# Will this change to a Trainium2 kernel pass its check?

The kernel runs 3 model parts in a row (persimmon, moonl, qwen317) on the 8 cores of one Trainium2 chip. It is written with Tile and Bass and kept as a source tree under src/, which a build step joins into one file. The check builds it, runs it in the instruction-level simulator with the race detector on, and compares the outputs with a reference. The source before the change passes.

## The change

~~~diff
--- a/src/ending.py
+++ b/src/ending.py
@@ -16,6 +16,8 @@
             with job.section():
                 copies, _ = mlp.down(job, t, out, banks, gate_up.ready)
                 job.result([out], copies)
+                if t == 4:
+                    middle.release(job)
             if t == 4:
                 x.stack_rows(m.recv5[:, :WIDTH], out[112:128, :WIDTH])
             x.scatter(getattr(m, f"recv{t}")[:, :WIDTH], out[:, :WIDTH])
@@ -41,10 +43,11 @@
     x.gather(m.group2[:], own[:])
     x.stack_rows(m.splits[:].rearrange("p j n -> p (j n)"), m.split_rows[16:32].rearrange("p j n -> p (j n)"))
     pages = persimmon_tail.pages(job)
+    down(4)
     x.to_first(pages[:2])
     with job.tc.If(job.rank < 1):
         x.store(job.outs[0], pages[:2], range(2))
-    down(4, 0, 1)
+    down(0, 1)
     with job.section():
         gate_up.blocks(2, range(2))
         copies = enter.pick(job, m.recv5, m.splits, banks)
@@ -65,12 +68,12 @@
         finish.clear(job, [read])
         scored = attend.scores(job, m.banks[6], flip_bank)
         softened = attend.soften(job, m.banks[6], scored)
-        tail.rows_out(job, 1, m.ring(5, 7))
-        tail.rows_out(job, 0, m.ring(5, 7))
+        mixed = attend.values(job, m.banks[7], flip_bank, softened)
+        tail.rows_out(job, 1, m.ring(0, 2))
+        tail.rows_out(job, 0, m.ring(0, 2))
     x.to_first(tail.pages(job, range(5)))
     with job.section():
-        mixed = attend.values(job, m.banks[7], flip_bank, softened)
-        finish.product(job, mixed, m.banks[0])
+        finish.product(job, mixed, m.banks[5])
     x.gather(m.partials3[:], m.y3[:].rearrange("p (k c) -> p k c", k=1))
     with job.tc.If(job.rank < 1):
         x.store(job.outs[1], tail.pages(job, range(5)), range(5))
--- a/src/handover.py
+++ b/src/handover.py
@@ -17,9 +17,13 @@
             if t == 3:
                 project.widen_angles(job)
                 attention.silence_copy(job)
+            wait = job.up_ready, *job.wdn_marks
             if t == 4:
+                copies, _ = mlp.down(job, t, out, banks, wait, range(2))
                 normed = norm_entry(job, 0)
-            copies, _ = mlp.down(job, t, out, banks, (job.up_ready, *job.wdn_marks))
+                copies += mlp.down(job, t, out, banks, wait, range(2, 4))[0]
+            else:
+                copies, _ = mlp.down(job, t, out, banks, wait)
             job.result([out], copies)
         x.scatter(getattr(m, f"recv{t}")[:], out[:])
     with job.section():
--- a/src/moonl/middle.py
+++ b/src/moonl/middle.py
@@ -49,4 +49,7 @@
     low = job.V.tick(dve.tensor_tensor(m.split_rows[:, 1, :], m.res21[:], m.split_rows[:, 0, :], Op.subtract))
     job.tail_marks[1] = [*job.tail_marks[1], low]
     job.result([m.split_rows], [low])
+def release(job):
+    job.touch(job.mem.split_rows)
+    hold(job.pool, job.G.tick(job.pool.memset(job.mem.split_rows[:, 0, :1], 0.0)))
 
--- a/src/persimmon/program.py
+++ b/src/persimmon/program.py
@@ -62,19 +62,18 @@
         rows = tile(3)
     x.scatter(received[3][:], rows[:])
     with job.section():
-        measured = measure(0, 3, marks)
+        rooted = middle.root(job, 0, measure(0, 3, marks))
         first = sums(1, 0, 5)
         advance(steps, 1)
-        rooted = middle.root(job, 0, measured)
+        normed = middle.norm_rows(job, 0, rooted)
         second = sums(1, 1, 4)
-        measure(1, 0, first)
-        advance(steps, 1)
-        normed = middle.norm_rows(job, 0, rooted)
-        third = sums(1, 2, 5)
         advance(steps, 1)
         own0 = middle.flip(job, 0, normed, m.banks[0:2])
     x.gather(m.gathered0[:], own0[:])
     with job.section():
+        measure(1, 0, first)
+        third = sums(1, 2, 5)
+        advance(steps, 1)
         measure(1, 1, second)
         fourth = sums(1, 3, 4)
         measure(1, 2, third)
~~~

## Review

The diff rewrites several sections of src/ending.py: down(4) moves before x.to_first, a release of split_rows enters the t == 4 section, and attend.values moves to an earlier section. What order of sections, exchanges and banks does the old src/ending.py set?

~~~text
$ cat -n src/ending.py | sed -n '1,80p'
1	from src.moonl import middle, mlp, tail
2	from src.moonl.config import HIDDEN_BLOCKS, WIDTH
3	from src.persimmon import tail as persimmon_tail
4	from src.qwen317 import attend, enter, finish, prepare, project
5	from src.qwen317 import plan as qwen317_plan
6	def fillers(job):
7	    job.key_marks = [None] * 8
8	    return [lambda bank, pair=pair: prepare.flip_keys(job, pair, bank) for pair in range(8)]
9	def run(job, projected, attended, left):
10	    m, x = job.mem, job.exchange
11	    banks, sum_banks, flip_bank = m.ring(0, 1, 2, 3), m.ring(6, 7), m.banks[4]
12	    gate_up = mlp.GateUp(job)
13	    def down(*tiles):
14	        for t in tiles:
15	            out = job.send_rows()
16	            with job.section():
17	                copies, _ = mlp.down(job, t, out, banks, gate_up.ready)
18	                job.result([out], copies)
19	            if t == 4:
20	                x.stack_rows(m.recv5[:, :WIDTH], out[112:128, :WIDTH])
21	            x.scatter(getattr(m, f"recv{t}")[:, :WIDTH], out[:, :WIDTH])
22	    with job.section():
23	        normed = middle.norm_rows(job, middle.sum_rows(job, 1, sum_banks))
24	        for i, fill in enumerate(left):
25	            fill(m.banks[2 + i % 2])
26	        gate_up.blocks(0, range(1))
27	        own = middle.flip(job, 1, normed, m.banks[4:6])
28	        middle.split_tokens(job, normed)
29	    x.gather(m.group1[:], own[:])
30	    with job.section():
31	        gate_up.blocks(0, range(1, 3))
32	        normed = middle.norm_rows(job, middle.sum_rows(job, 2, sum_banks))
33	        gated = gate_up.blocks(0, range(3, HIDDEN_BLOCKS))
34	        job.result([m.group0], [gated])
35	        gated = gate_up.blocks(1, range(HIDDEN_BLOCKS))
36	        job.result([m.group1], [gated])
37	        own = middle.flip(job, 2, normed, m.banks[4:6])
38	        enter.selections(job)
39	        prepare.tables(job)
40	        qwen317_plan.load_weights(job, [projected])
41	    x.gather(m.group2[:], own[:])
42	    x.stack_rows(m.splits[:].rearrange("p j n -> p (j n)"), m.split_rows[16:32].rearrange("p j n -> p (j n)"))
43	    pages = persimmon_tail.pages(job)
44	    x.to_first(pages[:2])
45	    with job.tc.If(job.rank < 1):
46	        x.store(job.outs[0], pages[:2], range(2))
47	    down(4, 0, 1)
48	    with job.section():
49	        gate_up.blocks(2, range(2))
50	        copies = enter.pick(job, m.recv5, m.splits, banks)
51	    x.to_first(pages[2:])
52	    with job.section():
53	        prepare.clear(job, [attended])
54	        gate_up.blocks(2, range(2, 3))
55	        enter.flip(job, copies, flip_bank)
56	        gated = gate_up.blocks(2, range(3, HIDDEN_BLOCKS))
57	        job.result([m.group2], [gated])
58	        enter.measure(job, copies)
59	        read = project.project(job, m.banks[5])
60	        qwen317_plan.load_values(job, [gated])
61	    with job.tc.If(job.rank < 1):
62	        x.store(job.outs[0], pages[2:], range(2, 6))
63	    down(2, 3)
64	    with job.section():
65	        finish.clear(job, [read])
66	        scored = attend.scores(job, m.banks[6], flip_bank)
67	        softened = attend.soften(job, m.banks[6], scored)
68	        tail.rows_out(job, 1, m.ring(5, 7))
69	        tail.rows_out(job, 0, m.ring(5, 7))
70	    x.to_first(tail.pages(job, range(5)))
71	    with job.section():
72	        mixed = attend.values(job, m.banks[7], flip_bank, softened)
73	        finish.product(job, mixed, m.banks[0])
74	    x.gather(m.partials3[:], m.y3[:].rearrange("p (k c) -> p k c", k=1))
75	    with job.tc.If(job.rank < 1):
76	        x.store(job.outs[1], tail.pages(job, range(5)), range(5))
77	    with job.section():
78	        finish.tokens(job, m.banks[6])
79	        finish.total(job, m.partials3, m.banks[6])
80	    with job.tc.If(job.rank < 1):
~~~

src/ending.py lines 41 to 47 show the old order: stack_rows from split_rows, to_first, store, then down(4, 0, 1). The diff adds release after split_tokens in src/moonl/middle.py. What do norm_rows and split_tokens do there, and which waits do they use?

~~~text
$ cat -n src/moonl/middle.py | sed -n '1,60p'
1	from concourse import mybir
2	from src.common.flip import flip_rows
3	from src.common.fold import fold
4	from src.common.norms import inverse_root
5	from src.common.order import hold
6	from src.common.tables import column
7	from src.moonl import enter
8	from src.moonl.config import BLOCKS, EPS, WIDTH
9	Op, Act = mybir.AluOpType, mybir.ActivationFunctionType
10	PIECES = (((0, (0, 1), slice(0, 32)),), ((1, (1,), slice(0, 32)),), ((1, (0,), slice(0, 16)), (0, (2,), slice(32, 48))))
11	FLIPPED = ((32, slice(None)), (32, slice(1, 2)), (48, slice(0, 3, 2)))
12	def sum_rows(job, group, banks):
13	    m, summed = job.mem, []
14	    for half, tiles, part in PIECES[group]:
15	        x, res = getattr(m, f"rows{half}"), getattr(m, f"res2{half}")
16	        received = [getattr(m, f"recv{3 * half + j}") for j in tiles]
17	        job.touch(x, res)
18	        hold(job.dve, *job.tail_marks[half])
19	        places = [(j, r[:, :WIDTH]) for j, r in zip(tiles, received)]
20	        marks, read = fold(job, places, part.stop, range(WIDTH // 512), banks, x, res, None, part.start)
21	        job.result(received, [read])
22	        if group == 2:
23	            square = enter.mean_square(job, part, res, marks)
24	        else:
25	            measured = enter.measure(job, part, res, marks, m.middle_normed)
26	        summed.append((part, res))
27	    if group == 2:
28	        both = m.room3[:48, :]
29	        measured = inverse_root(job, both[:, 1:2], both[:, 0:1], 1.0, EPS, square)
30	    return [(*each, measured) for each in summed]
31	def norm_rows(job, summed):
32	    job.touch(*(res for _, res, _ in summed))
33	    return [enter.scale(job, part, res, measured, job.mem.middle_normed) for part, res, measured in summed]
34	def flip(job, group, normed, banks):
35	    m, (rows, keep) = job.mem, FLIPPED[group]
36	    out = getattr(m, f"owngroup{group}")
37	    job.touch(m.middle_normed, m.vec_cols)
38	    block = lambda k: m.middle_normed[:rows, 128 * k : 128 * k + 128]
39	    gain = lambda k: column(job, "moonl_g_m", k)
40	    marks, job.normed2_read = flip_rows(job, block, rows, BLOCKS, banks, out, gain, None, normed, keep)
41	    job.result([out], marks)
42	    return out
43	def split_tokens(job, summed):
44	    m, act, dve = job.mem, job.act, job.dve
45	    job.touch(m.res21)
46	    hold(act, *summed)
47	    high = job.A.tick(act.activation(m.split_rows[:, 0, :], m.res21[:], Act.Copy))
48	    hold(dve, high)
49	    low = job.V.tick(dve.tensor_tensor(m.split_rows[:, 1, :], m.res21[:], m.split_rows[:, 0, :], Op.subtract))
50	    job.tail_marks[1] = [*job.tail_marks[1], low]
51	    job.result([m.split_rows], [low])
~~~

The diff names split_rows, y3, recv5, splits, partials3, m.ring, job.result and job.touch. Where in src/ are these tiles and calls defined and used?

~~~text
$ grep -rnE 'split_rows|recv5|\.splits|def ring|def result|def touch|def send_rows|def section|send_rows|tail_marks|def measure|middle\.(root|norm_rows)|\"y3|partials3' src
src/ending.py:15:            out = job.send_rows()
src/ending.py:20:                x.stack_rows(m.recv5[:, :WIDTH], out[112:128, :WIDTH])
src/ending.py:23:        normed = middle.norm_rows(job, middle.sum_rows(job, 1, sum_banks))
src/ending.py:32:        normed = middle.norm_rows(job, middle.sum_rows(job, 2, sum_banks))
src/ending.py:42:    x.stack_rows(m.splits[:].rearrange("p j n -> p (j n)"), m.split_rows[16:32].rearrange("p j n -> p (j n)"))
src/ending.py:50:        copies = enter.pick(job, m.recv5, m.splits, banks)
src/ending.py:74:    x.gather(m.partials3[:], m.y3[:].rearrange("p (k c) -> p k c", k=1))
src/ending.py:79:        finish.total(job, m.partials3, m.banks[6])
src/handover.py:9:    job.tail_marks[half] = tail.rows_out(job, HALVES[half], m.ring(6, 7))[-1:]
src/handover.py:11:    return enter.norm(job, slice(0, rows(half)), own, job.tail_marks[half], m.entry_normed)
src/handover.py:15:        out = job.send_rows()
src/handover.py:30:    m, x, out = job.mem, job.exchange, job.send_rows()
src/handover.py:45:    x.scatter(m.recv5[:], out[:])
src/handover.py:57:    job.tail_marks, job.normed2_read, job.latn_read = [None, None], None, None
src/handover.py:61:    steps = units.tiles(ORDER, job.send_rows)
src/qwen317/plan.py:26:    put("partials3", (128, 8, 1, 256), BF16, 33792, (11, 11))
src/qwen317/plan.py:28:    put("y3", (128, 256), BF16, 177152, (11, 11))
src/qwen317/enter.py:49:def measure(job, copies):
src/moonl/plan.py:61:    put("split_rows", (32, 2, 1536), BF16, 173056, (9, 9))
src/moonl/enter.py:19:def measure(job, part, src, wait, normed):
src/moonl/middle.py:18:        hold(job.dve, *job.tail_marks[half])
src/moonl/middle.py:47:    high = job.A.tick(act.activation(m.split_rows[:, 0, :], m.res21[:], Act.Copy))
src/moonl/middle.py:49:    low = job.V.tick(dve.tensor_tensor(m.split_rows[:, 1, :], m.res21[:], m.split_rows[:, 0, :], Op.subtract))
src/moonl/middle.py:50:    job.tail_marks[1] = [*job.tail_marks[1], low]
src/moonl/middle.py:51:    job.result([m.split_rows], [low])
src/moonl/program.py:35:        own = middle.flip(job, 0, middle.norm_rows(job, summed), m.banks[0:2])
src/schedule.py:13:    buffers = [m.gathered0, m.gathered1, m.gathered2, m.tokens0, m.tokens1, m.latent0, m.latent1, m.partials3]
src/schedule.py:15:    buffers += m.numbered("group", range(3)) + [m.splits]
src/common/arena.py:34:    def ring(self, *numbers):
src/common/job.py:24:    def section(self):
src/common/job.py:32:    def send_rows(self):
src/common/job.py:35:    def touch(self, *tensors):
src/common/job.py:40:    def result(self, tensors, marks):
src/persimmon/opening.py:59:    def measure(self, t):
src/persimmon/middle.py:32:def measure(job, group, marks, chunks):
src/persimmon/program.py:18:        steps = attention.begin(job).tiles(range(6), job.send_rows)
src/persimmon/program.py:45:    def measure(group, n, marks):
src/persimmon/program.py:68:        rooted = middle.root(job, 0, measured)
src/persimmon/program.py:72:        normed = middle.norm_rows(job, 0, rooted)
src/persimmon/program.py:84:        rooted = middle.root(job, 1, measure(1, 3, fourth))
(43 lines in all)
~~~

The middle.py and grep lines show split_tokens writing split_rows and src/common/job.py lines 24 to 40 defining section, send_rows, touch and result. What does each of these do to order readers and writers?

~~~text
$ cat -n src/common/job.py | sed -n '1,70p'
1	from contextlib import contextmanager
2	from src.common.arena import Arena
3	from src.common.exchange import Exchange
4	from src.common.order import Clock, hold
5	from src.common.stream import Stream
6	class Job:
7	    def __init__(self, tc, ins, outs):
8	        self.tc, self.nc, self.ins, self.outs = tc, tc.nc, ins, outs
9	        nc = tc.nc
10	        self.pe, self.dve, self.act, self.pool, self.sp = nc.tensor, nc.vector, nc.scalar, nc.gpsimd, nc.sync
11	        self.P, self.V, self.A, self.G = (Clock(tc, f"{n}_count") for n in ("pe", "dve", "act", "pool"))
12	        self.mem = Arena(nc)
13	        self.early, self.late = tc.alloc_semaphore("section_open"), tc.alloc_semaphore("section_result")
14	        self.stream = Stream(self, depth=12)
15	        self.exchange = Exchange(self)
16	        self.rank_on_act, self._rank = self.act.partition_id(), None
17	        self.done, self.results, self.sends = None, [], 0
18	    @property
19	    def rank(self):
20	        if self._rank is None:
21	            self._rank = self.sp.partition_id()
22	        return self._rank
23	    @contextmanager
24	    def section(self):
25	        self.done, self.results = {(self.early, 1): [], (self.late, 1): []}, []
26	        with self.tc.tile_critical(done=self.done):
27	            self.pe.nop().then_inc(self.early, 1)
28	            yield
29	            hold(self.pool, *self.results)
30	            self.pool.nop().then_inc(self.late, 1)
31	        self.done = None
32	    def send_rows(self):
33	        self.sends = self.sends % 3 + 1
34	        return getattr(self.mem, f"send{self.sends - 1}")
35	    def touch(self, *tensors):
36	        listed = self.done[self.early, 1]
37	        for t in tensors:
38	            if all(t.name != x.name for x in listed):
39	                listed.append(t[:])
40	    def result(self, tensors, marks):
41	        self.done[self.late, 1] += [t[:] for t in tensors]
42	        self.results += marks
~~~

src/ending.py calls x.stack_rows, x.scatter, x.to_first, x.store and x.gather, and the diff reorders some of them against compute. Which queues, semaphores and waits does src/common/exchange.py set for them?

~~~text
$ cat -n src/common/exchange.py | sed -n '1,80p'
1	from contextlib import contextmanager
2	from concourse import mybir
3	from concourse.replica_groups import get_cc_xor_peer_info
4	CORES = 8
5	ALL = [list(range(CORES))]
6	class Exchange:
7	    def __init__(self, job):
8	        self.job, self.call, self.used = job, None, 0
9	    @contextmanager
10	    def block(self, buffers, sends):
11	        with self.job.tc.collective(replica_groups=ALL, sems=sends, shared_outs=buffers) as self.call:
12	            self.used = 0
13	            yield
14	    def send(self, dst, src, **pattern):
15	        sem = self.call.sems[self.used]
16	        self.used += 1
17	        count = self.call.remote_dma_broadcast_einops(dst, src, remote_sem=sem, **pattern)
18	        self.call.wait_inc(sem, count, acquire=[dst])
19	    def scatter(self, dst, src):
20	        self.send(dst, src, rearrange="R (S i) n -> S (R i) n")
21	    def gather(self, dst, src):
22	        self.send(dst, src, repeat="R p k i -> S p R k i")
23	    def stack_rows(self, dst, src):
24	        self.send(dst, src, repeat="R p n -> S (R p) n")
25	    def to_first(self, pages):
26	        sem = self.call.sems[self.used]
27	        self.used += 1
28	        for arm in self.job.tc.SwitchCoreId([mybir.EngineType.Pool], n=128):
29	            rank = arm.logical % CORES
30	            first = arm.logical - rank
31	            if rank:
32	                peer = get_cc_xor_peer_info(arm.logical, rank)
33	                to = dict(pid=peer.peer_pid, routing_id=peer.peer_routing_id, dma_engine_mask=peer.peer_dma_mask)
34	                for page, rows in pages:
35	                    self.call.remote_dma(page[16 * rank : 16 * rank + 16, :], rows, remote_sem=sem, **to)
36	            else:
37	                masks = [get_cc_xor_peer_info(first + r, r).peer_dma_mask for r in range(1, CORES)]
38	                count = len(pages) * sum(m.bit_count() for m in masks)
39	                self.call.wait_inc(sem, count, acquire=[page[:] for page, _ in pages])
40	    def store(self, out, pages, tiles):
41	        for t, (page, rows) in zip(tiles, pages):
42	            self.job.sp.dma_start(out[128 * t : 128 * t + 16, :], rows)
43	            self.job.sp.dma_start(out[128 * t + 16 : 128 * t + 128, :], page[16:, :])
~~~

The grep printed src/moonl/plan.py line 61, which puts split_rows at 173056. Which tiles of the plan share those bytes, and in which stages do they live?

~~~text
$ cat -n src/moonl/plan.py | sed -n '1,80p'
1	import concourse.bass as bass
2	import numpy as np
3	from src.common import attend
4	from src.common.arena import BF16, F32
5	EIGHT, FOUR = ("core_a", "core_b", "hbm"), ("core_a", "core_b")
6	SHARDS = {
7	    "moonl_w_q": (None, FOUR),
8	    "moonl_w_lift": (None, FOUR),
9	    "moonl_w_o": (FOUR, None),
10	    "moonl_w_gate": (None, EIGHT),
11	    "moonl_w_up": (None, EIGHT),
12	    "moonl_w_down": (EIGHT, None),
13	}
14	VECTORS = [f"moonl_{n}" for n in ("g_a", "g_c", "g_m")]
15	def place(mem):
16	    put = mem.place
17	    put("tokens0", (128, 8, 12, 48), BF16, 24576, (5, 7))
18	    put("tokens1", (128, 8, 12, 32), BF16, 33792, (5, 7))
19	    put("group0", (128, 8, 12, 32), BF16, 24576, (8, 9))
20	    put("group1", (128, 8, 12, 16), BF16, 30720, (8, 9))
21	    put("group2", (128, 8, 12, 32), BF16, 33792, (8, 9))
22	    put("latent0", (128, 8, 4, 48), BF16, 39936, (5, 7))
23	    put("latent1", (128, 8, 4, 32), BF16, 43008, (5, 7))
24	    put("v2", (128, 5, 256), BF16, 45056, (7, 8))
25	    put("krT", (128, 5, 128), BF16, 47616, (7, 8))
26	    put("wq2", (128, 12, 384), BF16, 49152, (4, 7))
27	    put("wkv", (128, 12, 448), BF16, 58368, (4, 7))
28	    put("wlift", (128, 3, 512), BF16, 69120, (4, 7))
29	    put("wgu", (128, 12, 1024), BF16, 73728, (5, 9))
30	    put("wo2", (128, 2, 1536), BF16, 98304, (5, 8))
31	    put("wdn2", (128, 4, 1536), BF16, 139264, (7, 10))
32	    put("qnT", (128, 2, 5, 128), BF16, 151552, (7, 8))
33	    put("knT", (128, 2, 5, 128), BF16, 154112, (7, 8))
34	    put("hid2T", (128, 4, 5, 128), BF16, 151552, (9, 10))
35	    put("res20", (48, 1536), F32, 156672, (8, 11))
36	    put("res21", (32, 1536), F32, 164864, (8, 11))
37	    attend.place(mem, "m_", 173056, (8, 8))
38	    put("own0", (128, 12, 48), BF16, 193536, (5, 7))
39	    put("ownlat0", (128, 4, 48), BF16, 194688, (5, 7))
40	    put("own1", (128, 12, 32), BF16, 195072, (5, 7))
41	    put("ownlat1", (128, 4, 32), BF16, 195840, (5, 7))
42	    put("owngroup0", (128, 12, 32), BF16, 193536, (8, 10))
43	    put("owngroup1", (128, 12, 16), BF16, 194304, (8, 10))
44	    put("owngroup2", (128, 12, 32), BF16, 194688, (8, 10))
45	    put("entry_normed", (48, 1536), BF16, 156672, (6, 7))
46	    put("middle_normed", (48, 1536), BF16, 130048, (8, 9))
47	    put("lat32", (48, 128), F32, 104448, (5, 7))
48	    put("latn", (48, 512), BF16, 104960, (5, 7))
49	    put("room3", (128, 8), F32, 210816, (5, 11))
50	    put("own_angles", (48, 2, 2, 32), BF16, 210848, (1, 7))
51	    put("angles2", (128, 2, 5, 32), BF16, 211104, (1, 7))
52	    put("odd_flag", (128, 1), F32, 211744, (0, 8))
53	    put("qrz", (128, 2, 5, 128), BF16, 122880, (7, 8))
54	    put("wide_angles", (128, 2, 5, 128), BF16, 176896, (5, 7))
55	    put("latp", (128, 3, 5, 128), BF16, 173056, (7, 7))
56	    put("qt", (128, 384), F32, 135424, (7, 7))
57	    put("qx", (128, 384), F32, 136960, (7, 7))
58	    put("qraw", (128, 384), BF16, 138496, (7, 7))
59	    put("yrows0", (48, 1536), BF16, 103424, (10, 11))
60	    put("yrows1", (32, 1536), BF16, 46080, (10, 11))
61	    put("split_rows", (32, 2, 1536), BF16, 173056, (9, 9))
62	    put("splits", (128, 2, 1536), BF16, 39936, (9, 11))
63	    for t in range(5):
64	        put(f"leaf{t}", (128, 1536), BF16, 90112 + 3072 * (t - 3) if t > 2 else 139264 + 3072 * t, (10, 11) if t > 2 else (11, 11))
65	    for i in range(2):
66	        put(f"turn2_{i}", (128, 5, 128), F32, 125440 + 2560 * i, (7, 7))
67	        put(f"silu{i}", (128, 384), F32, 162816 + 8192 * i, (9, 10))
68	def load_projections(job, after):
69	    m, ins, load = job.mem, job.ins, job.stream.load
70	    job.touch(m.wq2, m.wkv, m.wlift, m.angles2, m.own_angles, m.odd_flag)
71	    odd = job.rank % 2
72	    by_block = lambda name: ins[f"moonl_{name}"].rearrange("(k p) c -> p k c", p=128)
73	    job.wkv_mark = load(m.wkv[:], by_block("w_kv"), after)
74	    job.wq2_marks = []
75	    for h in range(2):
76	        for first, width, at in ((0, 128, 128 * h), (128, 64, 256 + 64 * h)):
77	            src = by_block("w_q")[:, :, bass.ds(odd * 192 + (192 * h + first), width)]
78	            job.wq2_marks.append(load(m.wq2[:, :, at : at + width], src, after))
79	    job.wlift_mark = load(m.wlift[:], by_block("w_lift")[:, :, bass.ds(odd * 256, 512)], after)
80	    job.angle2_marks = []
~~~

The plan puts split_rows at 173056 with (9, 9). Job section opens with a pe nop on early and ends with a pool nop on late. The pages of persimmon_tail go out by to_first after down(4) in the diff. Do persimmon tiles share the split_rows bytes?

~~~text
$ cat -n src/persimmon/plan.py | sed -n '14,80p'
14	        put(f"input{t}", (128, 2048), BF16, 4096 * t, (0, 0))
15	    put("first1", (128, 8, 16, 48), BF16, 12288, (0, 0))
16	    put("gathered0", (128, 8, 16, 32), BF16, 24576, (1, 4))
17	    put("gathered1", (128, 8, 16, 16), BF16, 32768, (1, 4))
18	    put("gathered2", (128, 8, 16, 48), BF16, 36864, (1, 4))
19	    put("hT", (128, 16, 768), BF16, 24576, (0, 0))
20	    for i in range(6):
21	        put(f"recv{i}", (128, 2048), BF16, 4096 * i, (1, 11))
22	    put("wqkv", (128, 3, 16, 256), BF16, 49152, (0, 0))
23	    put("wup", (128, 16, 1024), BF16, 73728, (0, 4))
24	    put("wdn0", (128, 2, 2048), BF16, 106496, (3, 6))
25	    put("wdn1", (128, 6, 2048), BF16, 114688, (0, 6))
26	    put("qz", (128, 4, 768), BF16, 106496, (0, 2))
27	    put("wo", (128, 2, 2048), BF16, 139264, (0, 2))
28	    put("kT", (128, 2, 768), BF16, 147456, (1, 2))
29	    put("v", (128, 6, 256), BF16, 153600, (0, 2))
30	    put("hidT", (128, 8, 6, 128), BF16, 139264, (3, 6))
31	    for i in range(2):
32	        put(f"qk{i}", (128, 8, 64), F32, 156672 + 2048 * i, (0, 0))
33	        put(f"turned{i}", (128, 8, 64), F32, 160768 + 2048 * i, (0, 0))
34	        put(f"squares{i}", (128, 8, 64), F32, 164864 + 2048 * i, (0, 0))
35	        put(f"crossed{i}", (128, 8, 32), F32, 168960 + 1024 * i, (0, 0))
36	        put(f"qkr{i}", (128, 512), BF16, 171008 + 1024 * i, (0, 0))
37	        put(f"qk_sums{i}", (128, 16), F32, 180288 + 64 * i, (0, 1))
38	    put("turn_a", (128, 6, 2, 64), F32, 206432, (0.5, 0.5))
39	    put("turn_b", (128, 6, 2, 32), F32, 193536, (0.5, 0.5))
40	    put("angles", (128, 2, 6, 16), BF16, 177792, (0, 0))
41	    put("head_gain", (128, 2, 64), F32, 183744, (0, 0))
42	    put("small_rows", (1, 896), BF16, 184256, (0, 0))
43	    put("norm_cols16", (128, 2, 16), BF16, 179968, (0, 0))
44	    put("norm_cols", (128, 2, 16), F32, 180032, (0, 0))
45	    put("qkv_bias", (128, 768), BF16, 195072, (0.5, 0.5))
46	    put("room_b", (128, 32), F32, 180416, (0, 0))
47	    put("normed1", (48, 2048), BF16, 173056, (0, 0))
48	    put("table32", (128, 608), F32, 181248, (0, 0))
49	    put("vec_rows", (128, 128), BF16, 186048, (0, 0))
50	    put("base0", (49, 2048), BF16, 49152, (1, 2))
51	    put("res0", (48, 2048), F32, 156672, (1, 5))
52	    put("res1", (48, 2048), F32, 164864, (1, 7))
53	    for i in range(2):
54	        put(f"relu{i}", (128, 384), F32, 151552 + 1536 * i, (3, 4))
55	    attend.place(mem, "p_", 173056, (1, 2))
56	    for i in range(3):
57	        put(f"send{i}", (128, 2048), BF16, 181248 + 4096 * i, (1, 10))
58	    put("firstT1", (128, 16, 48), BF16, 195072, (0, 0))
59	    put("flipped0", (128, 16, 32), BF16, 193536, (1, 4))
60	    put("flipped1", (128, 16, 16), BF16, 194560, (1, 4))
61	    put("flipped2", (128, 16, 48), BF16, 195072, (1, 4))
62	    put("rows0", (48, 2048), BF16, 196608, (0, 11))
63	    put("rows1", (48, 2048), BF16, 200704, (0, 11))
64	    for t, at in enumerate((98304, 102400, 173056, 177152, 24576, 28672)):
65	        put(f"page{t}", (128, 2048), BF16, at, (9, 9) if t < 2 else (10, 10))
66	    put("table16", (128, 608), BF16, 204800, (0, 11))
67	    put("vec_cols", (128, 128), F32, 212032, (0, 11))
68	    put("bias_rows", (33, 2048), BF16, 206432, (1, 7))
69	    put("ones", (33, 128), BF16, 211776, (0, 7))
70	    put("room", (128, 32), F32, 210528, (0, 11))
71	    put("room2", (128, 32), F32, 210656, (0, 11))
72	    put("eps", (128, 2), F32, 210784, (0, 11))
73	def load_tile(job, t):
74	    x = getattr(job.mem, f"input{t}")
75	    job.touch(x)
76	    job.x_marks.append(job.stream.load(x[:], job.ins["persimmon_x"][128 * t : 128 * t + 128, :]))
77	def load_norm_columns(job, batch):
78	    m, ins = job.mem, job.ins
79	    job.touch(m.norm_cols16)
80	    for j, n in enumerate(("g_a", "b_a")):
~~~

src/persimmon/plan.py lines 64-65 place page2 at 173056 and page3 at 177152, stage 10; split_rows, 32 by 2 by 1536 BF16 from 173056, spans 6144 bytes and shares bytes with both. The new release touches split_rows. Where does Tile define tile_critical, collective, remote_dma, wait_inc and acquire?

~~~text
$ grep -rnE 'def (tile_critical|collective|wait_inc|remote_dma\w*|SwitchCoreId|_?\w*(acquire|barrier|ready)\w*)|shared_outs' lib/concourse
(library or docs, not printed)
~~~

The diff also reorders src/persimmon/program.py around lines 62 to 80, moving middle.root and measure(1, 0, first). Which banks do sums use in that span, and in which order do sums, measure, root and advance come?

~~~text
$ cat -n src/persimmon/program.py | sed -n '30,96p'
30	        step()
31	        first.flip(4, 7)
32	        first.measure(5)
33	        step()
34	        step()
35	        first.finish(5)
36	        step()
37	        first.flip(5, 7)
38	        first.close()
39	    return first.own, steps, waiting
40	def attention_and_up(job, own, steps, waiting, begun, raised):
41	    m, x = job.mem, job.exchange
42	    received = m.numbered("recv", range(6))
43	    def sums(group, n, bank):
44	        return middle.sum_rows(job, group, own[0], Ring([m.banks[bank]]), range(n, n + 1), True)
45	    def measure(group, n, marks):
46	        return middle.measure(job, group, marks, range(n, n + 1))
47	    def tile(t):
48	        _, rows, copies = finish(steps)
49	        job.result([rows], copies)
50	        return rows
51	    for t, rows in waiting:
52	        x.scatter(received[t][:], rows[:])
53	    with job.section():
54	        rows = tile(2)
55	    x.scatter(received[2][:], rows[:])
56	    with job.section():
57	        marks = sums(0, 0, 5)
58	        for n, bank in ((1, 4), (2, 5), (3, 4)):
59	            advance(steps, 1)
60	            before, marks = marks, sums(0, n, bank)
61	            measure(0, n - 1, before)
62	        rows = tile(3)
63	    x.scatter(received[3][:], rows[:])
64	    with job.section():
65	        measured = measure(0, 3, marks)
66	        first = sums(1, 0, 5)
67	        advance(steps, 1)
68	        rooted = middle.root(job, 0, measured)
69	        second = sums(1, 1, 4)
70	        measure(1, 0, first)
71	        advance(steps, 1)
72	        normed = middle.norm_rows(job, 0, rooted)
73	        third = sums(1, 2, 5)
74	        advance(steps, 1)
75	        own0 = middle.flip(job, 0, normed, m.banks[0:2])
76	    x.gather(m.gathered0[:], own0[:])
77	    with job.section():
78	        measure(1, 1, second)
79	        fourth = sums(1, 3, 4)
80	        measure(1, 2, third)
81	        rows = tile(4)
82	    x.scatter(received[4][:], rows[:])
83	    with job.section():
84	        rooted = middle.root(job, 1, measure(1, 3, fourth))
85	        normed = middle.norm_rows(job, 1, rooted)
86	        rows = tile(5)
87	    x.scatter(received[5][:], rows[:])
88	    assert next(steps, None) is None
89	    with job.section():
90	        own1 = middle.flip(job, 1, normed, m.banks[4:6])
91	    x.gather(m.gathered1[:], own1[:])
92	    up = mlp.Up(job)
93	    with job.section():
94	        up.blocks(0, range(0, 4))
95	        banks = m.ring(6, 7)
96	        for n in range(4):
~~~

The lib grep pointed to tile_rust.pyi lines 695 and 849 and bass.py line 811, and program.py with the diff shows that the new order keeps one advance after each of the first three sums of group 1. The open question is page2 over split_rows: where do the docs speak of acquire and peer writes?

~~~text
$ grep -rnE 'acquire|peer.{0,60}(ready|free|overwrit|slot)|tile_critical|done=|remote write|shared_outs|handshake' docs
(library or docs, not printed)
~~~

src/persimmon/program.py shows measure(1, 0, first) before norm_rows and flip in the old order. Do measure, root, norm_rows and flip in src/persimmon/middle.py share scratch, and which waits guard it?

~~~text
$ cat -n src/persimmon/middle.py | sed -n '8,75p'
8	from src.persimmon.config import BLOCKS, EPS
9	Op = mybir.AluOpType
10	PIECES = ((0, (0, 1), slice(0, 32)), (0, (2,), slice(32, 48)), (1, (0, 1, 2), slice(0, 48)))
11	FLIPPED = ((32, slice(None)), (48, slice(2, 3)), (48, slice(None)))
12	def tensors(job, group):
13	    half, tiles, part = PIECES[group]
14	    m = job.mem
15	    return getattr(m, f"rows{half}"), getattr(m, f"res{half}"), [(j, getattr(m, f"recv{3 * half + j}")) for j in tiles], part
16	def sum_rows(job, group, own, banks, chunks, by_act=False):
17	    m = job.mem
18	    rows, res, received, part = tensors(job, group)
19	    job.touch(res)
20	    if by_act:
21	        job.touch(m.base0)
22	        hold(job.pe, *job.base_marks)
23	        bias, by_act = None, (own_selection(job, part.stop), m.base0)
24	    else:
25	        job.touch(rows, m.ones, m.bias_rows)
26	        hold(job.pe, job.bias_row_marks[0], job.ones_ready)
27	        hold(job.dve, *own)
28	        bias = m.ones[0:1, :], m.bias_rows[0:1, :]
29	    marks, read = fold(job, received, part.stop, chunks, banks, rows, res, bias, part.start, by_act)
30	    job.result([tile for _, tile in received], [read])
31	    return marks
32	def measure(job, group, marks, chunks):
33	    _, res, _, part = tensors(job, group)
34	    job.touch(res, job.mem.room2)
35	    hold(job.dve, *marks)
36	    return part_stats(job, [(i, res[part, 512 * i : 512 * i + 512]) for i in chunks], job.mem.room2[part, :])
37	def root(job, group, measured):
38	    part = PIECES[group][2]
39	    job.touch(job.mem.room2)
40	    return layer_stats(job, measured, EPS, job.mem.room2[part, :], part.start)
41	def norm_rows(job, group, rooted):
42	    mean, scale, ready = rooted
43	    rows, res, _, part = tensors(job, group)
44	    job.touch(res, rows, job.mem.room2)
45	    hold(job.dve, ready)
46	    return job.V.tick(job.dve.tensor_scalar(rows[part, :], res[part, :], mean, scale, Op.subtract, Op.mult))
47	def flip(job, group, normed, banks):
48	    m, (count, keep) = job.mem, FLIPPED[group]
49	    rows, out = tensors(job, group)[0], getattr(m, f"flipped{group}")
50	    job.touch(rows, m.vec_cols)
51	    block = lambda k: rows[:count, 128 * k : 128 * k + 128]
52	    gain, bias = (lambda k: column(job, "persimmon_g_m", k)), (lambda k: column(job, "persimmon_b_m", k))
53	    marks, _ = flip_rows(job, block, count, BLOCKS, banks, out, gain, bias, (normed,), keep)
54	    job.result([out], marks)
55	    return out
~~~

The docs grep pointed to 02-tile.md lines 86 to 160. middle.py puts groups 0 and 1 in separate room2 rows. Which stages and bytes hold what the moved attend.values uses?

~~~text
$ grep -rnE 'put\(|def (values|soften|product|rows_out|down|pages|place)|touch\(|result\(' src/qwen317
src/qwen317/project.py:8:    job.touch(m.h3T, m.wqkv3, m.qk3, m.v3, m.turned3, m.crossed3, m.junk3, m.qkr3, m.stats3, m.turn3, bank.pair)
src/qwen317/plan.py:9:def place(mem):
src/qwen317/plan.py:11:    put("kcache", (128, 16, 512), BF16, 106496, (7, 11))
src/qwen317/plan.py:12:    put("wqkv3", (128, 16, 512), BF16, 57344, (8, 10))
src/qwen317/plan.py:13:    put("wo3", (128, 2, 2048), BF16, 49152, (8, 11))
src/qwen317/plan.py:14:    put("spread_o", (128, 2, 8, 128), BF16, 57344, (11, 11))
src/qwen317/plan.py:15:    put("vcache", (128, 16, 4, 128), BF16, 73728, (10, 11))
src/qwen317/plan.py:16:    put("spread_q", (128, 16, 32), BF16, 98304, (10, 11))
src/qwen317/plan.py:17:    put("spread_p", (128, 4, 16, 32), BF16, 99328, (10, 11))
src/qwen317/plan.py:18:    put("gain3", (32, 2, 128), BF16, 206432, (8, 11))
src/qwen317/plan.py:19:    put("angles3", (32, 2, 64), BF16, 206944, (8, 11))
src/qwen317/plan.py:20:    put("turn3", (32, 2, 2, 128), F32, 207200, (8, 11))
src/qwen317/plan.py:21:    put("pick", (32, 242), F32, 209248, (8, 11))
src/qwen317/plan.py:22:    put("place3", (32, 240), BF16, 138624, (9, 11))
src/qwen317/plan.py:23:    put("twice3", (128, 2, 32), BF16, 139104, (9, 11))
src/qwen317/plan.py:24:    put("x3", (32, 2048), BF16, 122880, (10, 11))
src/qwen317/plan.py:25:    put("width_gain3", (128, 16), BF16, 210216 // 32 * 32 + 32, (8, 11))
src/qwen317/plan.py:26:    put("partials3", (128, 8, 1, 256), BF16, 33792, (11, 11))
src/qwen317/plan.py:27:    put("squares3", (32, 2048), BF16, 126976, (11, 11))
src/qwen317/plan.py:28:    put("y3", (128, 256), BF16, 177152, (11, 11))
src/qwen317/plan.py:29:    put("y2", (128, 256), BF16, 177664, (11, 11))
src/qwen317/plan.py:30:    put("h3T", (128, 16, 32), BF16, 131072, (11, 11))
src/qwen317/plan.py:31:    put("qk3", (32, 2, 128), F32, 132096, (11, 11))
src/qwen317/plan.py:32:    put("v3", (32, 128), F32, 133120, (11, 11))
src/qwen317/plan.py:33:    put("turned3", (32, 2, 128), F32, 133632, (11, 11))
src/qwen317/plan.py:34:    put("crossed3", (32, 2, 128), F32, 134656, (11, 11))
src/qwen317/plan.py:35:    put("junk3", (32, 128), F32, 135680, (11, 11))
src/qwen317/plan.py:36:    put("qkr3", (32, 2, 128), BF16, 136192, (11, 11))
src/qwen317/plan.py:37:    put("stats3", (32, 16), F32, 136704, (11, 11))
src/qwen317/plan.py:38:    put("p3", (32, 512), BF16, 136768, (11, 11))
src/qwen317/plan.py:39:    put("mix3", (32, 128), F32, 137792, (11, 11))
src/qwen317/plan.py:40:    put("mixr3", (32, 128), BF16, 138304, (11, 11))
src/qwen317/plan.py:43:    job.touch(m.kcache)
src/qwen317/plan.py:49:    job.touch(m.vcache)
src/qwen317/plan.py:54:    job.touch(m.wqkv3, m.wo3)
src/qwen317/plan.py:63:    job.touch(m.gain3, m.angles3, m.pick, m.width_gain3)
src/qwen317/enter.py:9:    job.touch(m.twice3, m.table16)
src/qwen317/enter.py:16:    job.touch(m.x3, m.twice3)
src/qwen317/enter.py:20:        job.touch(bank.pair)
src/qwen317/enter.py:36:    job.result([stacked, splits], [read])
(57 lines in all)
~~~

The grep showed p3, mix3 and mixr3 at 136768 to 138560, y3 at 177152, and spread_q and spread_p over page0 and page1. It did not show mlp.down, fold or the bodies of attend.values and finish.product. What does the check report on the changed kernel?

## Verdict

1. split_rows (moonl/plan.py 61, 173056 to 179200) shares bytes with page2 and page3 (persimmon/plan.py 64-65), which peers write on core 0 in to_first(pages[2:]).
2. The change puts down(4) before to_first(pages[:2]). The new release touches split_rows, so the section likely waits for its stack_rows send, and the memset on Pool is held before the late nop (job.py 29-30). The copies for recv4 and recv5 leave after late; enter.pick reads recv5 on each peer before pages[2:] go out. Order then exists, if Pool keeps program order.
3. page0 and page1 are sent later than before; spread_q and spread_p lie over them, touched after the stores in traced order, likely tracked by Tile.
4. persimmon: group 0 and group 1 use separate rows of room2 (persimmon/middle.py 10, 36, 40), so measure(1, 0) after flip likely harms nothing. The advances stay three.
5. attend.values moves one section earlier; p3, mix3 and mixr3 do not overlap y3. rows_out takes banks 0 and 2, product bank 5; their waits were not read and stay open.
6. handover splits down(4) around norm_entry; mlp.down was not read, so its waits and counts stay open.
7. The page2 hazard weighs most and the release likely closes it; the kernel likely passes.

Forecast: passes.

## The check

~~~text
tile_stack_persimmon_moonl_qwen317.py: 43 modules, 2226 lines
Relative error of output 0 in the simulator: 3.856e-03
Relative error of output 1 in the simulator: 5.331e-03
Relative error of output 2 in the simulator: 5.058e-03
1 passed
~~~

## What the pass rests on

The check passed with errors 3.856e-03, 5.331e-03 and 5.058e-03, as forecast, though a pass does not show which order carried it. This patch drops the release call in src/ending.py alone. Does the race detector then report page2 or page3 against the stack_rows read of split_rows?

middle.release touches split_rows and writes it on Pool inside the down(4) section, so core 0 likely cannot send its recv5 rows before its stack_rows transfer has finished reading split_rows. Peers send pages[2:] only after enter.pick, which reads recv5. Without the release, nothing read so far ties the end of core 0's transfer to all peers to those later writes, and page2 at 173056 and page3 at 177152 share bytes with split_rows.

~~~diff
--- a/src/ending.py
+++ b/src/ending.py
@@ -17,7 +17,7 @@
                 copies, _ = mlp.down(job, t, out, banks, gate_up.ready)
                 job.result([out], copies)
                 if t == 4:
-                    middle.release(job)
+                    pass
             if t == 4:
                 x.stack_rows(m.recv5[:, :WIDTH], out[112:128, :WIDTH])
             x.scatter(getattr(m, f"recv{t}")[:, :WIDTH], out[:, :WIDTH])
~~~

The build likely passes, and the race detector likely reports a RaceCondition between a peer's write of page2 or page3 and core 0's read of split_rows for the splits transfer.

~~~text
tile_stack_persimmon_moonl_qwen317.py: 43 modules, 2226 lines
E   concourse.bass_interp.WorkerRaceCondition: Worker process crashed during simulation: 1 (exit code 1)
E   Worker 1 raised bass_rust.RaceCondition: Multi-core race on timed_kernel/page2_166: prior op issued by core 0, current op issued by core 1 (detected on core 0)
E   WRITE(timed_kernel/page2_166) without proper synchronization with prior op READ(timed_kernel/split_rows_227) that updates DMAHOSTGEN3_88 to 128, but this WRITE only waited on DMAHOSTGEN3_88 >= 112. The prior op reads the source of core 0's remote-DMA group 31: 8 of 8 directions arrived; core 0 semaphore 155: arrival value 2, this WRITE is ordered after 0; core 5 semaphore 155: arrival value 2, this WRITE is ordered after 0; core 3 semaphore 155: arrival value 4, this WRITE is ordered after 0; core 2 semaphore 155: arrival value 4, this WRITE is ordered after 0; core 4 semaphore 155: arrival value 4, this WRITE is ordered after 0; core 6 semaphore 155: arrival value 4, this WRITE is ordered after 0; core 1 semaphore 155: arrival value 4, this WRITE is ordered after 16; core 7 semaphore 155: arrival value 4, this WRITE is ordered after 0 (semaphore values counted in increments since the start of the program).
E   Prior Instruction I-5490 :  PL RemoteDMABroadcastHostgenTriggerAnt wait:S[collective_17_88]>=16 out=[dt.bfloat16@timed_kernel/splits_228_set:[[3072, 128], [1, 3072]]] in=[dt.bfloat16@timed_kernel/split_rows_227_set+49152:[[3072, 16], [1, 3072]]] contiguous_bytes=6144 remote_sem=155 remote_sem_name=collective_29_88 local_sem_update=SyncUpdate(sync_type='semaphore', id=168, ant_name='DMAHOSTGEN3_88', update_mode='sem-add-imm', update_value=16, update_reg=None) src_stride_d=0 src_stride_i=262144 src_stride_j=0 dst_stride_s=4194304 dst_stride_i=262144 dst_stride_j=0 dim_i=16 dim_j=1 dst_shared=False cce=0 cce_dtype=0 replica_group_size=8 port_peer_only=False  layer=timed_kernel
E   Current Instruction I-5958 :  PL RemoteDMAHostgenTriggerAnt wait:S[monotonic_255]>=R[Pool_monotonic_255_cnt] out=[dt.bfloat16@timed_kernel/page2_166_set+32768:[[2048, 16], [1, 2048]]] in=[dt.bfloat16@timed_kernel/rows0_162_set+65536:[[2048, 16], [1, 2048]]] local_sem_update=SyncUpdate(sync_type='semaphore', id=167, ant_name='DMAHOSTGEN2_88', update_mode='sem-add-imm', update_value=16, update_reg=None) dma_engine_masks=[65535] alu_ops=[0] n_srcs=[1] n_dsts=[1] dst_core_ids=[4] dst_routing_ids=[0] dst_write_sems=[161] dst_write_sem_names=['collective_35_88'] src_core_ids=[256] src_read_sems=[256] src_read_sem_names=['']  layer=timed_kernel
E   Prior READ AP: PhysicalAccessPattern(ap=[[3072, 16], [1, 3072]], offset=49152, dtype=dt.bfloat16, dynamic_ap_info=None, memref='timed_kernel/split_rows_227', memsetref='timed_kernel/split_rows_227_set', shape_register=None, bass_ap=None)
E   Current WRITE AP: PhysicalAccessPattern(ap=[[2048, 16], [1, 2048]], offset=32768, dtype=dt.bfloat16, dynamic_ap_info=None, memref='timed_kernel/page2_166', memsetref='timed_kernel/page2_166_set', shape_register=None, bass_ap=None)
E   Shadow view of prior READ:2084
E   Shadow view of current WRITE:2357
E   Prior Instruction Traceback:
E     File "test_sim_stack_persimmon_moonl_qwen317.py", line 1161, in test_tile_stack_persimmon_moonl_qwen317
E       _rtest()
E     File "test_sim_stack_persimmon_moonl_qwen317.py", line 867, in test_tile_stack_persimmon_moonl_qwen317
E       _ret = tile_stack_persimmon_moonl_qwen317_kernel(tc, ins, outs)
E     File "src/main.py:9, in tile_stack_persimmon_moonl_qwen317_kernel
E       schedule__run(common_job__Job(tc, ins, outs))
E     File "src/schedule.py:29, in schedule__run
E       ending__run(job, projected, units.read, fillers)
E     File "src/ending.py:44, in ending__run
E       x.stack_rows(m.splits[:].rearrange("p j n -> p (j n)"), m.split_rows[16:32].rearrange("p j n -> p (j n)"))
E     File "src/common/exchange.py:24, in stack_rows
E       self.send(dst, src, repeat="R p n -> S (R p) n")
E     File "src/common/exchange.py:17, in send
E       count = self.call.remote_dma_broadcast_einops(dst, src, remote_sem=sem, **pattern)
E     File "concourse/tile.py", line 989, in remote_dma_broadcast_einops
E     File "concourse/bass.py", line 830, in remote_dma_broadcast_einops
E   Current Instruction Traceback:
E     File "test_sim_stack_persimmon_moonl_qwen317.py", line 1161, in test_tile_stack_persimmon_moonl_qwen317
E       _rtest()
E     File "test_sim_stack_persimmon_moonl_qwen317.py", line 867, in test_tile_stack_persimmon_moonl_qwen317
E       _ret = tile_stack_persimmon_moonl_qwen317_kernel(tc, ins, outs)
E     File "src/main.py:9, in tile_stack_persimmon_moonl_qwen317_kernel
E       schedule__run(common_job__Job(tc, ins, outs))
E     File "src/schedule.py:29, in schedule__run
E       ending__run(job, projected, units.read, fillers)
E     File "src/ending.py:54, in ending__run
E       x.to_first(pages[2:])
E     File "src/common/exchange.py:35, in to_first
E       self.call.remote_dma(page[16 * rank : 16 * rank + 16, :], rows, remote_sem=sem, **to)
E     File "concourse/tile.py", line 1128, in remote_dma
1 failed
~~~

## Why

In src/moonl/plan.py split_rows starts at 173056 and shares bytes with page2 and page3 of src/persimmon/plan.py. Core 0's stack_rows transfer reads split_rows; peers later write those pages into core 0 by to_first(pages[2:]). The changed kernel, where middle.release touches and writes split_rows in the down(4) section, passed. With only that call removed, the race detector reported core 1's write of page2 against core 0's read of split_rows: the write had waited on DMAHOSTGEN3_88 >= 112, the read updates it to 128. The runs do not separate touch from memset, nor isolate the path to the peers through recv5 and enter.pick, which stays likely. In these runs, a peer's write over reused bytes raised no race where it was ordered after the end of the owner's outgoing read, and failed where it was not.

Read before the verdict: src/ending.py:1-80, src/moonl/middle.py:1-60, src/common/job.py:1-70, src/common/exchange.py:1-80, src/moonl/plan.py:1-80, src/persimmon/plan.py:14-80, src/persimmon/program.py:30-96, src/persimmon/middle.py:8-75.
